# Will this change to a Trainium2 kernel pass its check?

The kernel runs 3 model parts in a row (sdxl, openelm, qwen317) on the 8 cores of one Trainium2 chip. It is written with Tile and Bass and kept as a source tree under src/, which a build step joins into one file. The check builds it, runs it in the instruction-level simulator with the race detector on, and compares the outputs with a reference. The source before the change passes.

## The change

~~~diff
--- a/src/common/consts.py
+++ b/src/common/consts.py
@@ -41,8 +41,10 @@
     for i, e in enumerate((1e-5, 1e-6)):
         s.k.eps[e] = t["epsc"][:, i:i + 1]
         dve.did(dve.eng.memset(s.k.eps[e], e))
+    for part in (t["s_wo"][64:128, 2, :], t["mixS"][64:128, 2, :]):
+        dve.did(dve.eng.memset(part, 0.0))
     dve.did(dve.eng.tensor_copy(t["ident"][:, :], t["identf"][:, :]))
-    s.finished(dve, "identf", "ident", "epsc")
+    s.finished(dve, "identf", "ident", "epsc", "s_wo", "mixS")
 def make_pairs(s):
     t, pool = s.k.t, s.pool
     identf, pair2, pair4, lanes = t["identf"], t["pair2"], t["pair4"], t["lanes2"]
--- a/src/openelm/attn.py
+++ b/src/openelm/attn.py
@@ -12,6 +12,7 @@
     scored, exps = [], []
     for j, ps in enumerate(scores):
         pe.eng.matmul(ps, t["e_qT"][:, j, :], t["kvR"][0:64, :, j, :], start=True, stop=False)
+    for ps in scores:
         scored.append(pe.did(pe.eng.matmul(ps, t["ident"][:, :], t["e_mask"][:, :], start=False, stop=True)))
     pv = t.bank("e_attn", "values").bitcast(BF16)[:, 0:384].rearrange("p (j a n) -> p j a n", j=3, a=2)
     for j in range(KEY_HEADS):
--- a/src/openelm/ffn.py
+++ b/src/openelm/ffn.py
@@ -38,10 +38,11 @@
         clear(s, t["y1R"])
         own(s, t["y0R"], t["y0"])
         s.finished(s.pool, t["y0R"], t["y0"])
+        s.dve.did(s.dve.eng.memset(t["e_hid"][64:128, len(ROWS) - 1, :], 0.0))
         banks = Banks(s, "e_ffn")
         ready = up(s, banks)
-        partial_sums(s, banks, lambda a, m: t["e_hid"][0:ROWS[a], a, 128 * m:128 * m + 128], lambda a: t["e_wdn"][0:ROWS[a], a, :],
-                     range(len(ROWS)), ready, pieces(t), (s.act, s.dve, s.act))
+        partial_sums(s, banks, lambda a, m: t["e_hid"][:, a, 128 * m:128 * m + 128], lambda a: t["e_wdn"][:, a, :], range(len(ROWS)), ready,
+                     pieces(t), (s.act, s.dve, s.act))
         s.finished(s.pe, "ident", "e_hRa", "e_hRb", "e_wg", "e_wu", "e_wdn", "e_hid")
         s.finished(s.act, "e_sil", *k.pair)
         s.finished(s.dve, "e_sil", "e_hid", *k.pair)
--- a/src/openelm/plan.py
+++ b/src/openelm/plan.py
@@ -13,7 +13,7 @@
     ("e_wo", 53248, [128, 6, 1536], BF16, "s_ag", "e_attn"),
     ("e_wg", 71680, [128, 12, 448], BF16, "s_ag", "e_ffn"),
     ("e_wu", 82432, [128, 12, 448], BF16, "s_rs", "e_ffn"),
-    ("e_wdn", 93184, [128, 4, 1536], BF16, "e_kv", "e_ffn"),
+    ("e_wdn", 93184, [128, 4, 1536], BF16, "s_ag", "e_ffn"),
     ("e_tab", 207360, [96, 4, 5, 32], F32, "s_ffn", "e_in"),
     ("e_mask", 209920, [128, 256], BF16, "s_ffn", "e_attn"),
     ("e_cs", 210688, [96, 2, 32], BF16, "s_ag", "s_ffn"),
--- a/src/openelm/tables.py
+++ b/src/openelm/tables.py
@@ -15,6 +15,8 @@
     return out
 def make(s):
     t, pool = s.k.t, s.pool
+    s.dve.did(s.dve.eng.memset(t["e_wdn"][64:128, 3, :], 0.0))
+    s.finished(s.dve, t["e_wdn"])
     pool.wait(pool, pool.did(pool.eng.iota(t["e_ik"][:], pattern=[[16, 8], [128, 2], [1, 16]], base=0, channel_multiplier=0, allow_small_or_imprecise_dtypes=True)))
     pool.did(pool.eng.tensor_scalar(out=t["e_mask"][:], in0=t["e_ik"][:], scalar1=t["e_iq"][:, 0:1], scalar2=-1e30, op0=Alu.is_gt, op1=Alu.mult))
     for kind, (g0, c) in enumerate(((0, 0), (32, 1), (32, 0), (0, 1))):
--- a/src/sdxl/attn.py
+++ b/src/sdxl/attn.py
@@ -76,8 +76,7 @@
                 continue
             for i in slots:
                 s.pe.wait(s.act, self.mixes[i])
-                rows = SLOTS[i]
-                inst = s.pe.eng.matmul(ps[:, 0:width], t["mixS"][0:rows, i, 128 * m:128 * m + 128], t["s_wo"][0:rows, i, a:a + width], start=i == 0, stop=i == 2)
+                inst = s.pe.eng.matmul(ps[:, 0:width], t["mixS"][:, i, 128 * m:128 * m + 128], t["s_wo"][:, i, a:a + width], start=i == 0, stop=i == 2)
             if slots[-1] == 2:
                 lane = (s.dve, s.act)[(n + m) % 2]
                 s.ready(lane, lane.take(s.pe, s.pe.did(inst), t[name][:, at:at + width], ps[:, 0:width]), t[name])
--- a/src/sdxl/plan.py
+++ b/src/sdxl/plan.py
@@ -50,7 +50,7 @@
     ("vr", 193280, [128, 2, 320], BF16, "s_self", "s_self"),
     ("P", 194560, [128, 4, 512], BF16, "s_self", "s_self"),
     ("PT", 198656, [128, 3, 4, 256], BF16, "s_self", "s_self"),
-    ("mixS", 52480, [128, 3, 256], BF16, "s_self", "s_self"),
+    ("mixS", 52480, [128, 3, 256], BF16, "setup", "s_self"),
     ("xr", 204800, [128, 640], BF16, "setup", "s_oproj"),
     ("mem", 111360, [128, 2048], BF16, "setup", "s_self"),
     ("memT", 115456, [128, 16, 128], BF16, "s_self", "s_self"),
~~~

## Review

The diff moves mixS to phase setup at offset 52480 and e_wdn to phase s_ag at 93184, so both may now share bytes with tiles live in those phases. Which tiles does src/sdxl/plan.py place at those offsets, and in which phases do they live?

~~~text
$ cat -n src/sdxl/plan.py | sed -n '1,80p'
1	from src.common.arena import F32, BF16
2	BANKS = {
3	    "ln1": [("turned", (0, 1, 2), ()), ("vectors", (7,), ()), ("spare", (6,), ())],
4	    "qkv": [("spare", (6,), ()), ("k", (4, 5), ()), ("v", (7, 0), ()), ("q", (1, 2), ()), ("last", (3,), ()), ("mem", (4, 5), ("k",))],
5	    "attn": [("scores", (0, 1), ()), ("turned", (2, 3), ()), ("mixed", (4, 4, 4), ()), ("spare", (7,), ()), ("product", (6,), ()),
6	             ("out0", (5, 7, 6), ("product", "spare")), ("out1", (0, 1, 3, 2), ("scores", "turned")), ("idle", (4,), ("mixed",))],
7	    "rows": [("sums", (0, 1), ()), ("spread", (2, 3, 4, 5), ()), ("vectors", (7,), ()), ("small", (2,), ("spread",)),
8	             ("turned", (3, 2), ("spread", "small")), ("spare", (6,), ())],
9	    "cross": [("keys_turned", (7, 6), ()), ("queries", (4, 5, 7), ("keys_turned",)), ("scores", (0, 1, 2), ()),
10	              ("turned", (0, 1, 2), ("scores",)), ("spare", (3,), ()), ("mixed", (6, 7, 6), ("keys_turned", "queries")), ("next", (4, 5), ("queries",))],
11	    "ffn": [("spare", (7,), ()), ("ring", tuple(range(8)), ("spare",))],
12	    "sum": [("sums", (6, 7), ()), ("spare", (4,), ())],
13	}
14	REGIONS = [
15	    ("s_wq", 0, [128, 10, 320], BF16, "setup", "s_self"),
16	    ("s_wk", 6400, [128, 10, 320], BF16, "setup", "s_self"),
17	    ("s_wv", 12800, [128, 10, 320], BF16, "setup", "s_self"),
18	    ("s_wckv", 19200, [128, 2, 16, 160], BF16, "setup", "s_self"),
19	    ("s_wo", 29440, [128, 3, 1280], BF16, "setup", "s_self"),
20	    ("opS0", 47360, [128, 1280], BF16, "s_self", "s_mix"),
21	    *((f"opS1{c}", 49920 + 1280 * i, [128, 640], BF16, "s_self", "s_mix") for i, c in enumerate("ab")),
22	    ("s_wcq", 60160, [128, 10, 1280], BF16, "setup", "s_cq"),
23	    ("s_wco", 85760, [128, 10, 1280], BF16, "setup", "s_rows"),
24	    ("s_wg", 0, [128, 10, 640], BF16, "s_mix", "s_ffn"),
25	    ("s_wu", 12800, [128, 10, 640], BF16, "s_mix", "s_ffn"),
26	    ("s_wdn", 111360, [128, 5, 1280], BF16, "s_mix", "s_ffn"),
27	    ("stl", 132352, [128, 20], F32, "s_rows", "s_rows"),
28	    ("resid", 133376, [128, 640], F32, "s_oproj", "end"),
29	    ("rows6", 166912, [2, 6, 640], BF16, "setup", "s_rows"),
30	    ("row_down", 135936, [2, 640], BF16, "setup", "e_in"),
31	    ("norm4", 161792, [128, 4, 640], BF16, "s_rows", "s_rows"),
32	    ("xg", 199680, [128, 640], F32, "s_rows", "s_rows"),
33	    ("opR", 37120, [128, 2560], BF16, "s_self", "s_oproj"),
34	    ("ckR", 141312, [128, 8, 160], BF16, "s_self", "s_rows"),
35	    ("cvR", 143872, [128, 8, 160], BF16, "s_self", "s_rows"),
36	    ("h3Ra", 146432, [128, 8, 192], BF16, "s_ag", "s_ffn"),
37	    ("h3Rb", 149504, [128, 8, 192], BF16, "s_ag", "s_ffn"),
38	    ("h3Rc", 152576, [128, 8, 256], BF16, "s_ag", "s_ffn"),
39	    ("rsRa", 156672, [128, 3840], BF16, "s_rs", "e_in"),
40	    ("rsRb", 164352, [128, 1280], BF16, "s_rs", "e_in"),
41	    ("y0R", 166912, [128, 8, 640], BF16, "s_ffn", "end"),
42	    *((f"x{j}", 156672 + 2560 * j, [128, 1280], BF16, "setup", "s_self") for j in range(2)),
43	    *((f"xn{j}", 161792 + 2560 * j, [128, 1280], BF16, "s_self", "s_self") for j in range(2)),
44	    ("st1", 132608, [128, 64], F32, "s_self", "s_self"),
45	    ("st2", 132864, [128, 30], F32, "s_self", "s_self"),
46	    ("hT", 177152, [128, 10, 256], BF16, "s_self", "s_self"),
47	    *((name, a, [128, 2, 256], BF16, "s_self", "s_self") for name, a in (("qT", 187392), ("kTo", 188928), ("kTr", 190464))),
48	    *((name, a, [64, 256], BF16, "s_self", "s_self") for name, a in (("qT2", 188416), ("kTo2", 189952), ("kTr2", 191488))),
49	    ("vo", 192000, [128, 2, 320], BF16, "s_self", "s_self"),
50	    ("vr", 193280, [128, 2, 320], BF16, "s_self", "s_self"),
51	    ("P", 194560, [128, 4, 512], BF16, "s_self", "s_self"),
52	    ("PT", 198656, [128, 3, 4, 256], BF16, "s_self", "s_self"),
53	    ("mixS", 52480, [128, 3, 256], BF16, "s_self", "s_self"),
54	    ("xr", 204800, [128, 640], BF16, "setup", "s_oproj"),
55	    ("mem", 111360, [128, 2048], BF16, "setup", "s_self"),
56	    ("memT", 115456, [128, 16, 128], BF16, "s_self", "s_self"),
57	    ("ckvS", 146432, [128, 320], BF16, "s_self", "s_mix"),
58	    ("ckT", 179712, [128, 10, 128], BF16, "s_rows", "s_rows"),
59	    ("c_xn", 182272, [128, 640], BF16, "s_rows", "s_rows"),
60	    ("h2T", 183552, [128, 10, 64], BF16, "s_rows", "s_rows"),
61	    ("cqT", 186112, [128, 10, 64], BF16, "s_rows", "s_rows"),
62	    ("cmT", 187392, [128, 10, 64], BF16, "s_rows", "s_rows"),
63	    ("cP", 194560, [128, 10, 128], BF16, "s_rows", "s_rows"),
64	    ("cPT", 197120, [128, 10, 128], BF16, "s_rows", "s_rows"),
65	    ("stc", 132864, [128, 32], F32, "s_rows", "s_rows"),
66	    ("f_xn", 177152, [128, 640], BF16, "s_rows", "s_rows"),
67	    ("h3Sab", 139776, [128, 2, 3, 64], BF16, "s_rows", "s_ag"),
68	    ("h3Sc", 140544, [128, 2, 2, 64], BF16, "s_rows", "s_ag"),
69	    ("hid", 187392, [128, 5, 512], BF16, "s_ffn", "s_ffn"),
70	    ("gel", 192512, [128, 2, 512], BF16, "s_ffn", "s_ffn"),
71	    *((f"rsS{m}", 194560 + 2560 * m, [128, 1280], BF16, "s_ffn", "s_rs") for m in range(3)),
72	    *((f"rsS3{c}", 202240 + 1280 * i, [128, 640], BF16, "s_ffn", "s_rs") for i, c in enumerate("ab")),
73	    ("y0", 204800, [128, 640], BF16, "e_in", "end"),
74	]
~~~

In src/sdxl/plan.py no setup tile covers 52480 to 54016: opS1b (51200) ends at 52480 and s_wcq starts at 60160. s_wg (12800 bytes at 0), s_wdn (111360 to 124160), and others near 93184 need the other plan; s_wco covers 85760 to 111360 until s_rows, and e_wdn now begins at s_ag. Which openelm tiles lie on 93184 to 105472, and on 52480 to 54016, and when?

~~~text
$ cat -n src/openelm/plan.py | sed -n '1,60p'
1	from src.common.arena import F32, BF16
2	BANKS = {
3	    "e_intake": [("picked", (0,), ()), ("small", (1,), ()), ("turned", (2,), ()), ("spare", (7,), ())],
4	    "e_qkv": [("products", (4, 5), ()), ("kv_turned", (3,), ()), ("q_turned", (6,), ())],
5	    "e_attn": [("scores", (0, 1, 2), ()), ("turned", (3, 4, 5), ()), ("values", (6,), ()), ("spare", (7,), ()), ("mixed", (6,), ("values",)),
6	               ("sums", (0,), ("scores",)), ("small", (1,), ("scores",)), ("rows_turned", (2,), ("scores",))],
7	    "e_ffn": [("spare", (7,), ()), ("ring", tuple(range(8)), ("spare",))],
8	    "e_sum": [("sums", (0,), ()), ("spare", (4,), ())],
9	}
10	REGIONS = [
11	    ("e_wq", 25600, [128, 12, 768], BF16, "s_ag", "e_in"),
12	    ("e_wkv", 44032, [128, 2, 12, 192], BF16, "s_ag", "e_in"),
13	    ("e_wo", 53248, [128, 6, 1536], BF16, "s_ag", "e_attn"),
14	    ("e_wg", 71680, [128, 12, 448], BF16, "s_ag", "e_ffn"),
15	    ("e_wu", 82432, [128, 12, 448], BF16, "s_rs", "e_ffn"),
16	    ("e_wdn", 93184, [128, 4, 1536], BF16, "e_kv", "e_ffn"),
17	    ("e_tab", 207360, [96, 4, 5, 32], F32, "s_ffn", "e_in"),
18	    ("e_mask", 209920, [128, 256], BF16, "s_ffn", "e_attn"),
19	    ("e_cs", 210688, [96, 2, 32], BF16, "s_ag", "s_ffn"),
20	    ("e_g", 210816, [96, 2, 64], BF16, "s_ag", "s_ffn"),
21	    ("e_iq", 211072, [128, 1], F32, "s_ag", "s_ffn"),
22	    ("e_ik", 206080, [128, 256], BF16, "s_ffn", "s_ffn"),
23	    ("kvR", 139776, [128, 8, 3, 32], BF16, "e_kv", "e_attn"),
24	    ("e_hRa", 150528, [128, 8, 192], BF16, "e_ag", "e_ffn"),
25	    ("e_hRb", 153600, [128, 8, 192], BF16, "e_ag", "e_ffn"),
26	    ("e_rsRa", 156672, [128, 1536], BF16, "e_rs", "q_in"),
27	    ("e_rsRb", 159744, [128, 1536], BF16, "e_rs", "q_in"),
28	    ("y1R", 61440, [128, 8, 384], BF16, "e_ffn", "end"),
29	    ("ste", 132352, [128, 32], F32, "e_in", "q_in"),
30	    ("e_xn", 177152, [128, 384], BF16, "e_in", "e_attn"),
31	    ("e_hT", 178176, [128, 12, 32], BF16, "e_in", "e_in"),
32	    ("e_q5", 179200, [96, 5, 64], F32, "e_in", "e_in"),
33	    ("e_tmp", 180480, [96, 4, 5, 32], F32, "e_in", "e_in"),
34	    ("e_rot", 183040, [96, 6, 64], BF16, "e_in", "e_in"),
35	    ("e_kvS", 183808, [128, 96], BF16, "e_in", "e_kv"),
36	    ("e_qT", 184064, [64, 3, 128], BF16, "e_in", "e_attn"),
37	    ("e_v", 184832, [128, 3, 2, 64], BF16, "e_attn", "e_attn"),
38	    ("e_P", 185600, [128, 3, 256], BF16, "e_attn", "e_attn"),
39	    ("e_sq", 187392, [96, 5, 64], F32, "e_in", "e_in"),
40	    ("e_PT", 187392, [128, 3, 2, 128], BF16, "e_attn", "e_attn"),
41	    ("e_mT", 188928, [128, 6, 32], BF16, "e_attn", "e_attn"),
42	    ("e_hS", 189440, [128, 12, 32], BF16, "e_attn", "e_ag"),
43	    ("e_hid", 190208, [128, 4, 256], BF16, "e_ffn", "e_ffn"),
44	    ("e_sil", 192512, [128, 2, 256], BF16, "e_ffn", "e_ffn"),
45	    ("e_rsS0", 194560, [128, 1536], BF16, "e_ffn", "e_rs"),
46	    *((f"e_rsS1{c}", 197632 + 1536 * i, [128, 768], BF16, "e_ffn", "e_rs") for i, c in enumerate("ab")),
47	    ("y1", 200704, [128, 384], BF16, "q_in", "end"),
48	]
~~~

The sdxl plan left open who else lies on the bytes, and it did not show when initialisation happens. From the consts.py hunk: what precedes the new memsets?

~~~text
$ cat -n src/common/consts.py | sed -n '1,80p'
1	import numpy as np
2	from src.common.arena import F32, BF16
3	from src.common.kernel import Alu
4	VECTORS = {"sdxl_g_a": (0, 5, 256, 2), "sdxl_b_a": (0, 5, 256, 2), "sdxl_b_gate": (1, 5, 128, 1), "sdxl_b_up": (1, 5, 128, 1),
5	           "openelm_g_a": (1, 4, 384, 3), "openelm_g_m": (1, 4, 384, 3), "qwen317_g_m": (1, 4, 512, 4)}
6	def places(group):
7	    out, a, b = {}, 0, 0
8	    for name, (g, rows, width, tiles) in VECTORS.items():
9	        if g == group:
10	            out[name] = (a, b)
11	            a, b = a + width, b + rows * tiles
12	    return out
13	REGIONS = [
14	    ("ident", 130048, [128, 128], BF16, "setup", "end"),
15	    ("pair2", 130560, [128, 128], F32, "setup", "end"),
16	    ("pair4", 131072, [128, 128], F32, "setup", "end"),
17	    ("vecs0", 131584, [128, 20], F32, "s_self", "s_self"),
18	    ("vecs1", 131680, [128, 50], F32, "s_rows", "end"),
19	    ("vstage0", 209152, [5, 512], BF16, "setup", "s_self"),
20	    ("vstage1", 206080, [5, 1536], BF16, "setup", "s_rows"),
21	    ("epsc", 211904, [128, 2], F32, "setup", "end"),
22	    ("seal_act", 133248, [1, 1], F32, "setup", "end"),
23	    ("seal_dve", 133280, [1, 1], F32, "setup", "end"),
24	    ("turnXf", 54272, [128, 128], F32, "setup", "s_self"),
25	    ("turnX", 54784, [128, 128], BF16, "setup", "s_oproj"),
26	    ("sumE", 210432, [128, 2, 2, 16], BF16, "setup", "end"),
27	    ("sumF", 130304, [128, 2, 2, 2, 16], BF16, "setup", "s_oproj"),
28	    ("sumG", 210560, [128, 32], F32, "setup", "s_self"),
29	    ("lanes2", 132096, [2, 128], BF16, "setup", "e_in"),
30	    ("identf", 211968, [128, 128], F32, "setup", "end"),
31	]
32	def identity(k):
33	    table = k.nc.inline_tensor(np.eye(128, dtype=np.float32), name="identity")
34	    return [(k.t["identf"], k.t["identf"][:, :], table[:, :])]
35	def orders_of_halves():
36	    own = np.eye(128, dtype=np.float32)
37	    return np.stack([own, own.reshape(128, 2, 2, 32)[:, :, ::-1].reshape(128, 128)])
38	def make(s):
39	    t, dve = s.k.t, s.dve
40	    s.k.eps = {}
41	    for i, e in enumerate((1e-5, 1e-6)):
42	        s.k.eps[e] = t["epsc"][:, i:i + 1]
43	        dve.did(dve.eng.memset(s.k.eps[e], e))
44	    dve.did(dve.eng.tensor_copy(t["ident"][:, :], t["identf"][:, :]))
45	    s.finished(dve, "identf", "ident", "epsc")
46	def make_pairs(s):
47	    t, pool = s.k.t, s.pool
48	    identf, pair2, pair4, lanes = t["identf"], t["pair2"], t["pair4"], t["lanes2"]
49	    n = pool.did(pool.eng.memset(lanes[:], 1.0))
50	    for sign, base in ((1, 0), (-1, 63)):
51	        pool.wait(pool, n)
52	        n = pool.did(pool.eng.affine_select(out=lanes[:], in_=lanes[:], pattern=[[sign, 128]], compare_op=Alu.is_ge, fill=0.0, base=base, channel_multiplier=-64 * sign))
53	    do = lambda inst: pool.wait(pool, pool.did(inst))
54	    do(pool.eng.tensor_tensor(out=pair2[:, 0:64], in0=identf[:, 0:64], in1=identf[:, 64:128], op=Alu.add))
55	    do(pool.eng.tensor_tensor(out=pair4[:, 0:32], in0=pair2[:, 0:32], in1=pair2[:, 32:64], op=Alu.add))
56	    do(pool.eng.tensor_scalar(out=pair2[:, 0:64], in0=pair2[:, 0:64], scalar1=0.5, scalar2=None, op0=Alu.mult))
57	    pool.did(pool.eng.tensor_copy(pair2[:, 64:128], pair2[:, 0:64]))
58	    for q in range(1, 4):
59	        pool.did(pool.eng.tensor_copy(pair4[:, 32 * q:32 * q + 32], pair4[:, 0:32]))
60	    pool.did(pool.eng.tensor_copy(t["turnX"][:], t["turnXf"][:]))
61	    sum_e, sum_f, over_g = t["sumE"], t["sumF"], t["sumG"]
62	    pool.did(pool.eng.memset(sum_e[:], 0.0))
63	    do(pool.eng.memset(sum_f[:], 0.0))
64	    do(pool.eng.tensor_tensor(out=over_g[:], in0=identf[:, 0:32], in1=identf[:, 32:64], op=Alu.add))
65	    for g in range(2, 4):
66	        do(pool.eng.tensor_tensor(out=over_g[:], in0=over_g[:], in1=identf[:, 32 * g:32 * g + 32], op=Alu.add))
67	    for i in range(2):
68	        pool.did(pool.eng.tensor_tensor(out=sum_e[:, i, i, :], in0=over_g[:, 0:16], in1=over_g[:, 16:32], op=Alu.add))
69	        pool.did(pool.eng.tensor_copy(sum_f[:, i, :, i, :], over_g[:].rearrange("p (h t) -> p h t", h=2)))
70	    s.finished(pool, identf, pair2, pair4, lanes, sum_e, sum_f, over_g, t["turnX"], t["turnXf"])
71	def make_orders(s):
72	    t, pool = s.k.t, s.pool
73	    identf = t["identf"]
74	    pool.did(pool.eng.tensor_copy(t["pickQ"][:, :].rearrange("p (q t) -> p q t", q=4), identf[:, :].rearrange("p (q e) -> p q e", q=4)[:, :, 0:16]))
75	    s.finished(pool, identf, t["pickQ"])
76	def small_loads(k, group):
77	    out, stage = [], k.t[f"vstage{group}"]
78	    for name, (a, _) in places(group).items():
79	        _, rows, width, _ = VECTORS[name]
80	        out.append((stage, stage[0:rows, a:a + width], k.ins[name].rearrange("(r n) -> r n", r=rows)))
~~~

The OpenELM plan showed e_wdn (93184 to 105472) beside e_wu ending at 93184; the diff starts e_wdn at s_ag and puts memsets of s_wo and mixS before one finished on dve. Hazards: shared bytes, memset against the weight load, PE reading before the memset, DVE or pool blocked in tables. Where in src/common are finished and own defined?

~~~text
$ grep -rnE 'e_wdn|s_wo\b|"s_wo"|mixS|e_hid|def |consts\.make|tables\.make|small_loads' src/common
src/common/quarter.py:4:def pick(s, ps, y, lanes, pieces):
src/common/quarter.py:8:def rms_turn(s, ps, n, xn, st, small, bank, eps, stage=None):
src/common/warm.py:1:def warm(s, n, stage, use="spare", cut=1):
src/common/outputs.py:3:def clear(s, *buffers):
src/common/outputs.py:7:def own(s, dst, src):
src/common/outputs.py:9:def to_rank_zero(k, name, pairs):
src/common/arena.py:6:    def __init__(self, nc, steps):
src/common/arena.py:11:    def plan_banks(self, table):
src/common/arena.py:19:    def banks(self, stage, use):
src/common/arena.py:21:    def bank(self, stage, use, i=0):
src/common/arena.py:23:    def pair_of(self, stage, use, i=0):
src/common/arena.py:27:    def place(self, name, offset, shape, dtype, first, last):
src/common/arena.py:39:    def place_all(self, table):
src/common/arena.py:42:    def __getitem__(self, name):
src/common/banks.py:2:    def __init__(self, s, stage):
src/common/banks.py:5:    def take(self):
src/common/banks.py:11:    def read(self, q, lane, n):
src/common/peers.py:4:def arms(k):
src/common/peers.py:7:def route(arm, rank, to):
src/common/stream.py:2:def tiles(w, p=128):
src/common/stream.py:4:def runs(w, groups, tiles):
src/common/stream.py:6:def in_columns(tensor, part, source, n=2):
src/common/stream.py:9:def by_row(tensor, part, source):
src/common/stream.py:12:    def __init__(self, k, loads):
src/common/stream.py:15:    def issue(self, done, steps):
src/common/stream.py:26:    def go(self, *steps, sent=()):
src/common/order.py:4:    def __init__(self, name, eng, sem):
src/common/order.py:7:    def start(self):
src/common/order.py:9:    def did(self, inst):
src/common/order.py:13:    def wait(self, lane, n=None):
src/common/order.py:18:    def copy(self, out, src, scale=None):
src/common/order.py:24:    def take(self, pe, n, out, src, scale=None):
src/common/order.py:28:    def __init__(self, k, done):
src/common/order.py:33:    def ready(self, lane, n, *tensors):
src/common/order.py:35:    def finished(self, lane, *tensors):
src/common/order.py:37:    def early(self, lane, *parts):
src/common/order.py:44:    def touch(self, bank, *tensors):
src/common/order.py:48:    def seal(self, *lanes):
src/common/order.py:50:    def close(self):
src/common/order.py:58:def section(k, name):
(81 lines in all)
~~~

The question on shared bytes and the memset order still needs the call sites. Where in the whole of src are e_wdn, s_wo, mixS and e_hid named, and who calls the make functions?

~~~text
$ grep -rnE 'e_wdn|"s_wo"|s_wo|mixS|e_hid|consts\.|tables\.|_make|import make| make\(' src
src/sdxl/attn.py:2:from src.common.consts import make_pairs
src/sdxl/attn.py:71:        self.mixes[i] = s.act.take(s.pe, self.mixed, order(t["mixS"][0:m, i, :], "m r t"), order(mp[0:m, :], "r m t"))
src/sdxl/attn.py:80:                inst = s.pe.eng.matmul(ps[:, 0:width], t["mixS"][0:rows, i, 128 * m:128 * m + 128], t["s_wo"][0:rows, i, a:a + width], start=i == 0, stop=i == 2)
src/sdxl/attn.py:119:        s.finished(s.pe, "qT", "kTo", "kTr", "qT2", "kTo2", "kTr2", "vo", "vr", "P", "PT", "ident", "mixS", "s_wo", "memT", "s_wckv")
src/sdxl/attn.py:121:        s.finished(s.act, "P", "PT", "mixS", "st2", "epsc", *k.pair)
src/sdxl/plan.py:19:    ("s_wo", 29440, [128, 3, 1280], BF16, "setup", "s_self"),
src/sdxl/plan.py:53:    ("mixS", 52480, [128, 3, 256], BF16, "s_self", "s_self"),
src/sdxl/ffn.py:2:from src.common.consts import make_orders, vec
src/sdxl/ffn.py:43:        tables.make(s)
src/sdxl/loads.py:11:    wo, dst = ins["sdxl_w_o"], t["s_wo"]
src/schedule.py:10:    for table in (consts.REGIONS, s_plan.REGIONS, e_plan.REGIONS, q_plan.REGIONS):
src/schedule.py:26:            consts.make(s)
src/schedule.py:35:        setup.burst(k, "small_tables", k.pool, tables.small_loads(k))
src/common/setup.py:8:    table = k.nc.inline_tensor(consts.orders_of_halves(), name="orders_of_halves")
src/common/setup.py:14:    return out + [(t["row_down"], t["row_down"][:], row("b_down"))] + consts.small_loads(k, 1)
src/common/setup.py:22:    burst(k, "identity", k.sp, consts.identity(k))
src/common/setup.py:23:    burst(k, "small_first", k.sp, consts.small_loads(k, 0))
src/common/consts.py:38:def make(s):
src/openelm/tables.py:16:def make(s):
src/openelm/plan.py:16:    ("e_wdn", 93184, [128, 4, 1536], BF16, "e_kv", "e_ffn"),
src/openelm/plan.py:43:    ("e_hid", 190208, [128, 4, 256], BF16, "e_ffn", "e_ffn"),
src/openelm/ffn.py:26:        done[a] = gated(s, banks, gate, up_, t["e_sil"][:, a % 2, :], done[a - 2], t["e_hid"][:, a, :], Act.Silu)
src/openelm/ffn.py:29:                       t["e_hid"][0:64, last, :], Act.Silu)
src/openelm/ffn.py:43:        partial_sums(s, banks, lambda a, m: t["e_hid"][0:ROWS[a], a, 128 * m:128 * m + 128], lambda a: t["e_wdn"][0:ROWS[a], a, :],
src/openelm/ffn.py:45:        s.finished(s.pe, "ident", "e_hRa", "e_hRb", "e_wg", "e_wu", "e_wdn", "e_hid")
src/openelm/ffn.py:47:        s.finished(s.dve, "e_sil", "e_hid", *k.pair)
src/openelm/loads.py:12:    out["e_down"] = [(t["e_wdn"], t["e_wdn"][:, 0:3, :], tiles(w[0:384, :])), (t["e_wdn"], t["e_wdn"][0:64, 3, :], w[384:448, :])]
~~~

The greps gave src/common/order.py:28-58 for finished and seal, src/sdxl/ffn.py:43 for tables.make and src/schedule.py:26 for consts.make. How does finished order a tile's release, and what are the waits of ready, early and take?

~~~text
$ cat -n src/common/order.py | sed -n '1,75p'
1	from contextlib import contextmanager
2	from concourse import mybir
3	class Lane:
4	    def __init__(self, name, eng, sem):
5	        self.name, self.eng, self.sem = name, eng, sem
6	        self.start()
7	    def start(self):
8	        self.n, self.seen = 0, {}
9	    def did(self, inst):
10	        inst.then_inc(self.sem, 1)
11	        self.n += 1
12	        return self.n
13	    def wait(self, lane, n=None):
14	        n = lane.n if n is None else n
15	        if self.seen.get(lane.name, 0) < n:
16	            self.eng.wait_ge(lane.sem, n)
17	            self.seen[lane.name] = n
18	    def copy(self, out, src, scale=None):
19	        if self.name == "act":
20	            return self.did(self.eng.copy(out, src) if scale is None else self.eng.activation(out, src, mybir.ActivationFunctionType.Copy, scale=scale))
21	        if scale is None:
22	            return self.did(self.eng.tensor_copy(out, src))
23	        return self.did(self.eng.tensor_scalar(out=out, in0=src, scalar1=scale, scalar2=None, op0=mybir.AluOpType.mult))
24	    def take(self, pe, n, out, src, scale=None):
25	        self.wait(pe, n)
26	        return self.copy(out, src, scale)
27	class Section:
28	    def __init__(self, k, done):
29	        self.k, self.done, self.last, self.sealed = k, done, [], []
30	        self.pe, self.act, self.dve, self.pool = (k.lanes[n] for n in ("pe", "act", "dve", "pool"))
31	        for lane in k.lanes.values():
32	            lane.start()
33	    def ready(self, lane, n, *tensors):
34	        self.done.setdefault((lane.sem, n), []).extend(t[:] for t in tensors)
35	    def finished(self, lane, *tensors):
36	        self.last.append((lane, [self.k.t[t] if isinstance(t, str) else t for t in tensors]))
37	    def early(self, lane, *parts):
38	        for part in parts:
39	            if lane.name == "act":
40	                lane.did(lane.eng.copy(part, self.k.t["epsc"][0:part.shape[0], 0:1]))
41	            else:
42	                lane.did(lane.eng.memset(part, 0.0))
43	        lane.wait(lane)
44	    def touch(self, bank, *tensors):
45	        for t in tensors:
46	            col = self.k.t[t][:, 0, 0:1]
47	            self.pe.eng.matmul(bank[0:1, 0:1], col, col, start=True, stop=True)
48	    def seal(self, *lanes):
49	        self.sealed += lanes
50	    def close(self):
51	        for lane in self.sealed:
52	            mark = self.k.t["seal_" + lane.name]
53	            lane.did(lane.eng.copy(mark[:], self.k.t["epsc"][0:1, 0:1]) if lane.name == "act" else lane.eng.memset(mark[:], 0.0))
54	            self.finished(lane, mark)
55	        for lane, tensors in self.last:
56	            self.ready(lane, lane.n, *tensors)
57	@contextmanager
58	def section(k, name):
59	    done = {}
60	    with k.tc.tile_critical(name=name, done=done):
61	        s = Section(k, done)
62	        yield s
63	        s.close()
~~~

The same grep named src/schedule.py as the file that places the regions and calls consts.make. In which step and after which loads do consts.make and the phases run?

~~~text
$ cat -n src/schedule.py | sed -n '1,75p'
1	from src.common import consts, setup
2	from src.common.order import section
3	from src.common.stream import Stream
4	from src.openelm import attn as e_attn, ffn as e_ffn, hand_over, loads as e_loads, plan as e_plan, qkv as e_qkv, tables
5	from src.qwen317 import ffn as q_ffn, intake as q_intake, loads as q_loads, plan as q_plan
6	from src.sdxl import attn, ffn, loads as s_loads, plan as s_plan, qkv, rows
7	STEPS = ["setup", "s_self", "s_ckv", "s_mix", "s_oproj", "s_cq", "s_rows", "s_ag", "s_ffn", "s_rs", "e_in", "e_kv", "e_attn", "e_ag", "e_ffn", "e_rs",
8	         "q_in", "q_ag", "q_ffn", "q_rs", "q_sum", "end"]
9	def plan(k):
10	    for table in (consts.REGIONS, s_plan.REGIONS, e_plan.REGIONS, q_plan.REGIONS):
11	        k.t.place_all(table)
12	    for table in (s_plan.BANKS, e_plan.BANKS, q_plan.BANKS):
13	        k.t.plan_banks(table)
14	    return Stream(k, s_loads.loads(k) | e_loads.loads(k) | q_loads.loads(k))
15	def q(what, a, b):
16	    return [f"q_{what}{i}" for i in range(a, b)]
17	def run(k):
18	    stream = plan(k)
19	    with k.tc.manual_schedule():
20	        setup.load_first(k)
21	        stream.go("x", "qkv")
22	        stream.go("ckv", "wo")
23	        setup.load_rows(k)
24	        stream.go("wcq0", "wcq1", "wco0")
25	        with section(k, "constants") as s:
26	            consts.make(s)
27	        qkv.run(k)
28	        qkv.exchange(k)
29	        with attn.exchange(k):
30	            setup.load(k)
31	            attn.run(k)
32	        stream.go("wco1", "gate", "down0", "down1", sent=["opS0", "opS1a", "opS1b", "ckvS"])
33	        rows.run(k)
34	        ffn.gather(k)
35	        setup.burst(k, "small_tables", k.pool, tables.small_loads(k))
36	        stream.go("up", "e_qkv", "e_wo", "e_gate", sent=["h3Sab"])
37	        ffn.run(k)
38	        ffn.exchange(k)
39	        hand_over.finish(k)
40	        stream.go("e_up", *q("gate", 0, 5), sent=["rsS0", "rsS1", "rsS2", "rsS3a", "rsS3b"])
41	        with e_qkv.exchange(k):
42	            hand_over.run(k)
43	        stream.go("e_down", *q("gate", 5, 7), sent=["e_kvS"])
44	        e_attn.run(k)
45	        e_ffn.gather(k)
46	        stream.go(*q("gate", 7, 8), *q("up", 0, 8), *q("down", 0, 1), sent=["e_hS"])
47	        with e_ffn.exchange(k):
48	            e_ffn.run(k)
49	        stream.go(*q("down", 1, 2), sent=["e_rsS0", "e_rsS1a", "e_rsS1b"])
50	        q_intake.run(k)
51	        q_ffn.gather(k)
52	        q_intake.own_out(k)
53	        q_intake.send_out(k)
54	        stream.go(*q("down", 2, 4), sent=["q_hS"])
55	        hand_over.store_out(k)
56	        q_intake.store_out(k)
57	        q_ffn.run(k)
58	        q_ffn.exchange(k)
59	        q_ffn.finish(k)
~~~

The grep placed the tables.make call at src/sdxl/ffn.py:43. What stands before it on DVE and pool?

~~~text
$ cat -n src/sdxl/ffn.py | sed -n '1,60p'
1	from src.common.banks import Banks
2	from src.common.consts import make_orders, vec
3	from src.common.exchange import all_gather, pieces_to_owners, send_groups
4	from src.common.fold import start_from
5	from src.common.kernel import Act
6	from src.common.matmul import accumulate, gated, partial_sums
7	from src.common.order import section
8	from src.common.outputs import clear
9	from src.common.warm import warm
10	from src.openelm import tables
11	from src.sdxl.config import HIDDEN, ROWS_SENT
12	def pieces(t):
13	    return [(m, 0, t[f"rsS{m}"]) for m in range(3)] + [(3, 0, t["rsS3a"]), (3, 640, t["rsS3b"])]
14	def up(s, banks):
15	    t, rows = s.k.t, {}
16	    for name, tiles_ in zip(("h3Ra", "h3Rb", "h3Rc"), ROWS_SENT):
17	        view = t[name][:].rearrange("p r (k m t) -> p k m r t", k=len(tiles_), m=4)
18	        rows |= {kk: view[:, i] for i, kk in enumerate(tiles_)}
19	    gates, ups, done, order = {}, {}, {-2: 0, -1: 0}, list(rows)
20	    def product(out, w, i, steps=order):
21	        if steps[0] == order[0]:
22	            out[i] = banks.take()
23	        q, ps = out[i]
24	        n = accumulate(s, ps, lambda kk: w[:, kk, 128 * i:128 * i + 128], lambda kk: rows[kk], steps,
25	                       first=steps[0] == order[0], last=steps[-1] == order[-1])
26	        if n:
27	            out[i] = q, ps, n
28	    for steps in ROWS_SENT:
29	        for i in range(HIDDEN):
30	            product(gates, t["s_wg"], i, steps)
31	    for i in range(HIDDEN):
32	        product(ups, t["s_wu"], i)
33	        done[i] = gated(s, banks, gates[i], ups[i], t["gel"][:, i % 2, :], done[i - 2], t["hid"][:, i, :], Act.Gelu_apprx_tanh,
34	                        vec(s.k, "sdxl_b_gate", i), vec(s.k, "sdxl_b_up", i))
35	    return {i: (s.dve, done[i]) for i in range(HIDDEN)}
36	def run(k):
37	    t = k.t
38	    with section(k, "sdxl_ffn") as s:
39	        s.act.eng.preload_act_table(Act.Gelu_apprx_tanh)
40	        warm(s, 12, "ffn")
41	        clear(s, t["y0R"])
42	        make_orders(s)
43	        tables.make(s)
44	        banks = Banks(s, "ffn")
45	        ready = up(s, banks)
46	        partial_sums(s, banks, lambda i, m: t["hid"][:, i, 128 * m:128 * m + 128], lambda i: t["s_wdn"][:, i, :], range(HIDDEN), ready,
47	                     pieces(t), (s.dve, s.act, s.act))
48	        s.finished(s.pe, "ident", "h3Ra", "h3Rb", "h3Rc", "s_wg", "s_wu", "s_wdn", "hid")
49	        s.finished(s.act, "gel", "vecs1", *k.pair)
50	        s.finished(s.dve, "gel", "hid", "vecs1", *k.pair)
51	def gather(k):
52	    t, flat = k.t, "p j n -> p (j n)"
53	    all_gather(k, [(t[name][:], t["h3Sab"][:, c].rearrange(flat)) for c, name in enumerate(("h3Ra", "h3Rb"))] +
54	                  [(t["h3Rc"][:], t["h3Sc"][:].rearrange("p c j n -> p (c j n)"))], apart=True)
55	def exchange(k):
56	    t = k.t
57	    send_groups(k, pieces_to_owners([(t["rsRa"], [(1280 * m, t[f"rsS{m}"]) for m in range(3)]), (t["rsRb"], [(0, t["rsS3a"]), (640, t["rsS3b"])])]))
58	def finish(s):
59	    t, p = s.k.t, s.k.t.pair_of("sum", "sums")
60	    def add(m, b, name, at):
~~~

run() calls make_orders, which writes pickQ, then tables.make in one section; pickQ was in none of the plans read, and src/schedule.py:10 also places src/qwen317/plan.py. Which tiles there, pickQ first, lie on 93184 to 105472 or 52480 to 54016, and in which phases?

~~~text
$ cat -n src/qwen317/plan.py | sed -n '1,60p'
1	from src.common.arena import F32, BF16
2	BANKS = {
3	    "q_intake": [("picked", (2,), ()), ("small", (3,), ()), ("turned", (4,), ()), ("spare", (5,), ())],
4	    "q_ffn": [("gated", (0, 1, 2, 3), ()), ("turned", (4, 5), ()), ("spare", (7,), ()), ("down", (6, 7, 0, 1), ("gated", "spare"))],
5	    "q_sum": [("sums", (2, 3), ()), ("spare", (4,), ())],
6	}
7	REGIONS = [
8	    ("q_wg", 0, [128, 16, 768], BF16, "s_rs", "q_ffn"),
9	    ("q_wu", 24576, [128, 16, 768], BF16, "e_ag", "q_ffn"),
10	    *((f"q_wdn{a}", 105472 + 12288 * a, [128, 3, 2048], BF16, "e_ag", "q_ffn") for a in range(2)),
11	    ("pickQ", 211136, [128, 64], F32, "s_ffn", "q_sum"),
12	    ("q_hR", 147456, [128, 8, 192], BF16, "q_ag", "q_ffn"),
13	    ("q_rsR", 156672, [128, 2048], BF16, "q_rs", "q_sum"),
14	    ("y2R", 53248, [128, 4, 512], BF16, "q_sum", "end"),
15	    ("q_xn", 177152, [128, 512], BF16, "q_in", "q_in"),
16	    ("q_hS", 178176, [128, 12, 16], BF16, "q_in", "q_ag"),
17	    ("q_hT", 179200, [128, 16, 128], BF16, "q_ffn", "q_ffn"),
18	    ("q_sil", 183296, [128, 2, 384], BF16, "q_ffn", "q_ffn"),
19	    ("q_hn", 184832, [128, 768], BF16, "q_ffn", "q_ffn"),
20	    ("q_hid", 187392, [128, 6, 128], BF16, "q_ffn", "q_ffn"),
21	    *((f"q_rsS{n}", 194560 + 1024 * n, [128, 512], BF16, "q_ffn", "q_rs") for n in range(4)),
22	    *((f"y2_{b}", 201728 + 512 * b, [64, 256], BF16, "q_sum", "end") for b in range(2)),
23	]
~~~

The schedule showed the wo load is issued before the constants section, and finished only adds a tile to the final count of a lane. Which bytes of mixS does act write, and what does PE wait for before it reads mixS and s_wo?

~~~text
$ cat -n src/sdxl/attn.py | sed -n '1,80p'
1	from src.common.arena import BF16
2	from src.common.consts import make_pairs
3	from src.common.exchange import around, pieces_to_owners
4	from src.common.order import section
5	from src.common.softmax import divide, exponentials, minus_max
6	from src.common.warm import warm
7	from src.sdxl import cross_kv
8	from src.sdxl.config import SLOTS
9	CHUNKS = ((("opS0", 0, 0, 512), ("opS0", 512, 512, 512), ("opS0", 1024, 1024, 256)),
10	          (("opS1a", 0, 0, 512), ("opS1a", 512, 512, 128), ("opS1b", 0, 640, 512), ("opS1b", 512, 1152, 128)))
11	class Heads:
12	    def __init__(self, s):
13	        self.s = s
14	        self.exp, self.norm, self.turned, self.put, self.mixes = {}, {}, {}, {}, {}
15	    def cols(self, u):
16	        st = self.s.k.t["st2"]
17	        return st[:, 3 * u:3 * u + 1], st[:, 3 * u + 1:3 * u + 2], st[:, 3 * u + 2:3 * u + 3]
18	    def scores(self, u):
19	        s, t = self.s, self.s.k.t
20	        hd, j = u // 2, u % 2
21	        i, rows, cols = hd // 2, slice(64 * (hd % 2), 64 * (hd % 2) + 64), slice(128 * j, 128 * j + 128)
22	        q, *keys = (t[x][:] for x in ("qT2", "kTo2", "kTr2")) if hd == 4 else (t[x][rows, i, :] for x in ("qT", "kTo", "kTr"))
23	        ps, (nmax, tot, _) = t.bank("attn", "scores", u % 2), self.cols(u)
24	        if u > 1:
25	            s.pe.wait(s.act, self.exp[u - 2])
26	        for half in range(2):
27	            inst = s.pe.eng.matmul(ps[:, 256 * half:256 * half + 256], q[:, cols], keys[half], start=True, stop=True)
28	        n = minus_max(s, s.pe.did(inst), ps, nmax)
29	        if u >= 4:
30	            s.act.wait(s.pe, self.turned[u - 4])
31	        self.exp[u] = exponentials(s, n, [ps], [t["P"][:, u % 4, :]], nmax, tot)
32	    def normalize(self, u):
33	        _, tot, inv = self.cols(u)
34	        self.norm[u] = divide(self.s, self.exp[u], [self.s.k.t["P"][:, u % 4, :]], tot, inv)
35	    def turn(self, u):
36	        s, t, hd, j = self.s, self.s.k.t, u // 2, u % 2
37	        pt = t.bank("attn", "turned", hd % 2).bitcast(BF16).rearrange("p (k n) -> p k n", k=4)
38	        s.pe.wait(s.dve, self.norm[u])
39	        if hd >= 2:
40	            s.pe.wait(*self.put[hd - 2])
41	        for kt in range(4):
42	            inst = s.pe.eng.transpose(pt[:, kt, 128 * j:128 * j + 128], t["P"][:, u % 4, 128 * kt:128 * kt + 128], t["ident"][:, :])
43	        self.turned[u] = s.pe.did(inst)
44	        if hd == 4:
45	            lane, cols = (s.act, s.dve)[j], slice(128 * j, 128 * j + 128)
46	            n = lane.take(s.pe, self.turned[u], t["PT"][:, 2, :, cols], pt[:, :, cols])
47	            if j:
48	                self.put[hd] = lane, n
49	            else:
50	                s.pe.wait(lane, n)
51	        elif j:
52	            lane = s.dve if hd % 2 else s.act
53	            if hd >= 2:
54	                lane.wait(s.pe, self.mixed)
55	            self.put[hd] = lane, lane.take(s.pe, self.turned[u], t["PT"][:, hd % 2], pt)
56	    def mix(self, i):
57	        s, t, m = self.s, self.s.k.t, SLOTS[i]
58	        heads = range(2 * i, 2 * i + m // 64)
59	        for hd in heads:
60	            s.pe.wait(*self.put[hd])
61	        if i:
62	            s.pe.wait(s.act, self.mixes[i - 1])
63	        mp = t.bank("attn", "mixed", i)[:, 0:256]
64	        for kt in range(4):
65	            v = (t["vo"], t["vr"])[kt // 2][:, kt % 2, :]
66	            for hd in heads:
67	                p = 64 * (hd % 2)
68	                inst = s.pe.eng.matmul(mp[p:p + 64, :], v[:, 64 * hd:64 * hd + 64], t["PT"][:, (0, 1, 0, 1, 2)[hd], kt, :], start=kt == 0, stop=kt == 3)
69	        self.mixed = s.pe.did(inst)
70	        order = lambda ap, axes: ap.rearrange(f"p ({axes}) -> p r m t", r=8, m=2)
71	        self.mixes[i] = s.act.take(s.pe, self.mixed, order(t["mixS"][0:m, i, :], "m r t"), order(mp[0:m, :], "r m t"))
72	    def project(self, m, slots, only=range(4)):
73	        s, t = self.s, self.s.k.t
74	        for n, (ps, (name, at, a, width)) in enumerate(zip(t.banks("attn", f"out{m}"), CHUNKS[m])):
75	            if n not in only:
76	                continue
77	            for i in slots:
78	                s.pe.wait(s.act, self.mixes[i])
79	                rows = SLOTS[i]
80	                inst = s.pe.eng.matmul(ps[:, 0:width], t["mixS"][0:rows, i, 128 * m:128 * m + 128], t["s_wo"][0:rows, i, a:a + width], start=i == 0, stop=i == 2)
~~~

The section run() in src/sdxl/ffn.py showed that no other wait of DVE precedes tables.make beyond what the section brings. The diff widens the e_hid and e_wdn reads: on which lane and count is the last block of e_hid finished, and is the new memset below it?

~~~text
$ cat -n src/openelm/ffn.py | sed -n '1,55p'
1	from src.common.banks import Banks
2	from src.common.exchange import all_gather, around, pieces_to_owners
3	from src.common.kernel import Act
4	from src.common.matmul import gated, partial_sums
5	from src.common.order import section
6	from src.common.outputs import clear, own
7	from src.common.warm import warm
8	from src.openelm.config import KT, OWN, ROWS, TOKENS
9	def up(s, banks):
10	    t, half, last = s.k.t, KT // 2, len(ROWS) - 1
11	    h = [t[name][:].rearrange("p r (i m t) -> p i m r t", i=half, m=2) for name in ("e_hRa", "e_hRb")]
12	    inside = [[(0, w, 128 * a)] for a in range(last) for w in ("e_wg", "e_wu")] + [[(0, "e_wg", 384), (64, "e_wu", 384)]]
13	    taken = [banks.take() for _ in inside]
14	    def product(b, steps):
15	        n = 128 // len(inside[b])
16	        for i in steps:
17	            for p, w, col in inside[b]:
18	                inst = s.pe.eng.matmul(taken[b][1][p:p + n, 0:TOKENS], t[w][:, 3 * (i % 4) + i // 4, col:col + n], h[i // half][:, i % half],
19	                                       start=i == 0, stop=i == KT - 1)
20	        return s.pe.did(inst) if steps[-1] == KT - 1 else None
21	    for b in range(len(inside)):
22	        product(b, range(half))
23	    done = {-2: 0, -1: 0}
24	    for a in range(last):
25	        gate, up_ = ((taken[b][0], taken[b][1][:, 0:TOKENS], product(b, range(half, KT))) for b in (2 * a, 2 * a + 1))
26	        done[a] = gated(s, banks, gate, up_, t["e_sil"][:, a % 2, :], done[a - 2], t["e_hid"][:, a, :], Act.Silu)
27	    (q, ps), n = taken[-1], product(len(inside) - 1, range(half, KT))
28	    done[last] = gated(s, banks, (q, ps[0:64, 0:TOKENS], n), (q, ps[64:128, 0:TOKENS], n), t["e_sil"][64:128, last % 2, :], done[last - 2],
29	                       t["e_hid"][0:64, last, :], Act.Silu)
30	    return {a: (s.dve, done[a]) for a in range(last + 1)}
31	def pieces(t):
32	    return [(0, 0, t["e_rsS0"]), (1, 0, t["e_rsS1a"]), (1, 768, t["e_rsS1b"])]
33	def run(k):
34	    t = k.t
35	    with section(k, "openelm_ffn") as s:
36	        s.act.eng.preload_act_table(Act.Silu)
37	        warm(s, 16, "e_ffn")
38	        clear(s, t["y1R"])
39	        own(s, t["y0R"], t["y0"])
40	        s.finished(s.pool, t["y0R"], t["y0"])
41	        banks = Banks(s, "e_ffn")
42	        ready = up(s, banks)
43	        partial_sums(s, banks, lambda a, m: t["e_hid"][0:ROWS[a], a, 128 * m:128 * m + 128], lambda a: t["e_wdn"][0:ROWS[a], a, :],
44	                     range(len(ROWS)), ready, pieces(t), (s.act, s.dve, s.act))
45	        s.finished(s.pe, "ident", "e_hRa", "e_hRb", "e_wg", "e_wu", "e_wdn", "e_hid")
46	        s.finished(s.act, "e_sil", *k.pair)
47	        s.finished(s.dve, "e_sil", "e_hid", *k.pair)
48	def gather(k):
49	    t, src, half = k.t, k.t["e_hS"][:].rearrange("p k n -> p (k n)"), KT // 2 * OWN
50	    all_gather(k, [(t["e_hRa"][:], src[:, 0:half]), (t["e_hRb"][:], src[:, half:])], apart=True)
51	def exchange(k):
52	    t = k.t
53	    return around(k, pieces_to_owners([(t["e_rsRa"], [(0, t["e_rsS0"])]), (t["e_rsRb"], [(0, t["e_rsS1a"]), (768, t["e_rsS1b"])])]))
54	def finish(s):
55	    t, pe = s.k.t, s.pe
~~~

The lines showed pickQ at 211136, so clear of both ranges; mixS[0:m, i] written by act with m from SLOTS; and the last block of e_hid ready on dve. The earlier grep named src/sdxl/loads.py:11 for s_wo. Which partitions and slots does the wo load write, and does any rank's part meet s_wo[64:128, 2]?

~~~text
$ cat -n src/sdxl/loads.py | sed -n '1,40p'
1	from src.common.stream import in_columns, runs, tiles
2	from src.sdxl.config import KT_MEM
3	from src.sdxl.cross_kv import RUN
4	def loads(k):
5	    t, ins = k.t, k.ins
6	    out = {"x": [(t[f"x{j}"], t[f"x{j}"][:, :], ins["sdxl_x"][128 * j:128 * j + 128, :]) for j in range(2)]}
7	    out["qkv"] = [(t["s_w" + n], t["s_w" + n][:].rearrange("p (g j) n -> p g j n", j=2), runs(ins["sdxl_w_" + n], 5, 2)) for n in "kvq"]
8	    out["ckv"] = [(t["mem"], t["mem"][:], ins["sdxl_mem"][:, :])]
9	    out["ckv"] += [(t["s_wckv"], t["s_wckv"][:, i].rearrange("p (g j) n -> p g j n", j=RUN), runs(ins[n], KT_MEM // RUN, RUN))
10	                   for i, n in enumerate(("sdxl_w_ck", "sdxl_w_cv"))]
11	    wo, dst = ins["sdxl_w_o"], t["s_wo"]
12	    out["wo"] = [(dst, dst[:, 0:2, :], tiles(wo[0:256, :])), (dst, dst[0:64, 2, :], wo[256:320, :])]
13	    for n in ("cq", "co"):
14	        w, dst = tiles(ins["sdxl_w_" + n]), t["s_w" + n]
15	        for i in range(2):
16	            out[f"w{n}{i}"] = [(dst, dst[:, 5 * i:5 * i + 5, :], w[:, 5 * i:5 * i + 5, :])]
17	    for n in ("gate", "up"):
18	        dst, w = t["s_w" + n[0]], tiles(ins["sdxl_w_" + n])
19	        out[n] = [(dst, dst[:, 5 * i:5 * i + 5, :], w[:, 5 * i:5 * i + 5, :]) for i in range(2)]
20	    for i, load in enumerate(in_columns(t["s_wdn"], t["s_wdn"][:], tiles(ins["sdxl_w_down"]))):
21	        out[f"down{i}"] = [load]
22	    return out
~~~

The wo load fills s_wo[:, 0:2] and s_wo[0:64, 2], so it does not meet s_wo[64:128, 2]. Shared bytes are closed by the four plans. The waits that Tile places between sections were not read and stay open. Does the changed kernel pass the check?

## Verdict

1. The change widens the last contraction block from 64 to 128 partitions in two products, zeroes the added halves, starts mixS and e_wdn earlier, and splits a PE loop in src/openelm/attn.py.
2. Shared bytes: mixS covers 52480 + 3*256*2 = 54016. opS1b ends at 52480 and turnXf starts at 54272. e_wdn covers 93184 + 4*1536*2 = 105472. e_wu ends at 93184, s_wco ends its life in s_rows, q_wdn0 starts at 105472, and pickQ lies at 211136. No overlap is found in the four plans.
3. Memset against load: src/sdxl/loads.py:12 writes s_wo[0:64, 2]; src/openelm/loads.py:12 writes e_wdn[0:64, 3]. The memsets take 64:128. act writes mixS[0:m, i]; its slot 2 holds one head, likely 64 rows.
4. e_hid: the memset is on DVE before up(), and the last block is ready on DVE at a later count (src/openelm/ffn.py:28-30), which PE likely waits for in partial_sums. gated writes 0:64 only.
5. Order between sections: finished on DVE reports s_wo, mixS and e_wdn at its last count. Tile's waits for PE, act and the queues were not read, so this is open, likely sound. The wo load is issued first and e_down later, so no cycle shows.
6. Attention: the score matmuls use banks 0, 1, 2, two to a bank, so splitting the loop likely changes no accumulation.
7. Heaviest risk is step 5; it likely comes out ordered.

Forecast: passes.

## The check

~~~text
tile_stack_sdxl_openelm_qwen317.py: 41 modules, 1757 lines
Relative error of output 0 in the simulator: 4.892e-03
Relative error of output 1 in the simulator: 6.225e-03
Relative error of output 2 in the simulator: 7.336e-03
1 passed
~~~

## What the pass rests on

The check passed; the four plans held no overlap. Still unread is how PE waits for the zeros in e_hid[64:128, 3]: src/openelm/ffn.py issues that memset before up() and hands over done[a] counts of dve. Which waits does partial_sums put before the product that reads each block?

~~~text
$ grep -rnE . src/common/matmul.py
1:from src.common.kernel import Alu
2:def accumulate(s, ps, lhs, rhs, steps, first=True, last=True, ready=None):
3:    steps = list(steps)
4:    for i in steps:
5:        if ready:
6:            s.pe.wait(*ready[i])
7:        inst = s.pe.eng.matmul(ps, lhs(i), rhs(i), start=first and i == steps[0], stop=last and i == steps[-1])
8:    return s.pe.did(inst) if last else None
9:def gated(s, banks, gate, up, tmp, free, out, func, gate_bias=None, up_bias=None):
10:    act, dve, (gq, gp, g), (uq, up_, u) = s.act, s.dve, gate, up
11:    act.wait(s.pe, g)
12:    act.wait(dve, free)
13:    a = act.did(act.eng.activation(tmp, gp, func, **({} if gate_bias is None else dict(bias=gate_bias))))
14:    dve.wait(s.pe, u)
15:    dve.wait(act, a)
16:    if up_bias is None:
17:        n = dve.did(dve.eng.tensor_tensor(out=out, in0=up_, in1=tmp, op=Alu.mult))
18:    else:
19:        n = dve.did(dve.eng.scalar_tensor_tensor(out=out, in0=up_, scalar=up_bias, in1=tmp, op0=Alu.add, op1=Alu.mult))
20:    if banks:
21:        banks.read(gq, act, a)
22:        banks.read(uq, dve, n)
23:    return n
24:def partial_sums(s, banks, lhs, w, steps, ready, pieces, lanes):
25:    for m, c0, out in pieces:
26:        used = {}
27:        for n, a in enumerate(range(0, out.shape[-1], 512)):
28:            width = min(512, out.shape[-1] - a)
29:            q, ps = banks.take()
30:            c = accumulate(s, ps[:, 0:width], lambda i: lhs(i, m), lambda i: w(i)[:, c0 + a:c0 + a + width], steps, ready=ready)
31:            lane = lanes[n % len(lanes)]
32:            used[lane.name] = banks.read(q, lane, lane.take(s.pe, c, out[:, a:a + width], ps[:, 0:width]))
33:        for lane, c in used.values():
34:            s.ready(lane, c, out)
~~~

The answer: accumulate makes PE wait for ready[i], here done[i] on dve, before each block, so a memset issued before up() is covered by done[3] and one issued later is not. What does the check report when DVE issues that memset after the partial sums?

The widened down product reads e_hid[64:128, 3]. DVE zeroes those bytes before up(), so done[3], the count that PE waits for in accumulate, is above the count of the memset. With the memset after partial_sums, PE reads the bytes before they are written through e_hid. The last take of DVE waits for the last product, so the memset follows the reads and this order leaves no race. The reads should meet bytes last written through another tensor, likely hid of the sdxl section, which covers 187392 to 192512.

~~~diff
--- a/src/openelm/ffn.py
+++ b/src/openelm/ffn.py
@@ -38,11 +38,11 @@
         clear(s, t["y1R"])
         own(s, t["y0R"], t["y0"])
         s.finished(s.pool, t["y0R"], t["y0"])
-        s.dve.did(s.dve.eng.memset(t["e_hid"][64:128, len(ROWS) - 1, :], 0.0))
         banks = Banks(s, "e_ffn")
         ready = up(s, banks)
         partial_sums(s, banks, lambda a, m: t["e_hid"][:, a, 128 * m:128 * m + 128], lambda a: t["e_wdn"][:, a, :], range(len(ROWS)), ready,
                      pieces(t), (s.act, s.dve, s.act))
+        s.dve.did(s.dve.eng.memset(t["e_hid"][64:128, len(ROWS) - 1, :], 0.0))
         s.finished(s.pe, "ident", "e_hRa", "e_hRb", "e_wg", "e_wu", "e_wdn", "e_hid")
         s.finished(s.act, "e_sil", *k.pair)
         s.finished(s.dve, "e_sil", "e_hid", *k.pair)
~~~

Bad read: the run should stop at a matmul in src/common/matmul.py:7, reached from the OpenELM partial sums, whose read of e_hid meets bytes last written through another tensor or never written.

~~~text
tile_stack_sdxl_openelm_qwen317.py: 41 modules, 1757 lines
E   concourse.bass_interp.WorkerFailure: Worker process crashed during simulation: 1 (exit code 1), 2 (exit code 1), 3 (exit code 1), 4 (exit code 1), 5 (exit code 1), 6 (exit code 1), 7 (exit code 1), 8 (exit code 1)
E   Worker 1 raised RuntimeError: Attempt to read data for sbuf tensor timed_kernel/e_hid_212 (id: 125) accessed memory that's potentially conflicting with
E     - timed_kernel/hid_172 (debug: Some(OpDebugInfo(OpDebugInfoData { op_name: None, tensorizer_id: None, filename: Some("tile_stack_sdxl_openelm_qwen317.py"), lineno: Some(41), bass_funcname: Some("common_arena__Arena.place"), kernel_name: Some("test_tile_stack_sdxl_openelm_qwen317:timed_kernel"), 
E    [len(self.mem_ids) = 150]
E   caused by RuntimeError: in instruction I-4633: OpDebugInfo(OpDebugInfoData { op_name: None, tensorizer_id: None, filename: Some("tile_stack_sdxl_openelm_qwen317.py"), lineno: Some(523), bass_funcname: Some("common_matmul__accumulate"), kernel_name: Some("test_tile_stack_sdxl_openelm_qwen317:timed_kernel"), 
E   (The other workers' errors are in this exception's `raised`, and on stderr.)
1 failed
~~~

## Why

In the changed src/openelm/ffn.py, DVE issues the memset of e_hid[64:128, 3] before up(), so its count on DVE's semaphore is below done[3]. In src/common/matmul.py, accumulate makes PE wait for ready[i], here done[i], before each block's matmul. That version passed. With the memset moved after partial_sums, worker 1's read of e_hid, at a matmul in accumulate, met bytes potentially conflicting with hid. The runs isolate neither the zeros in s_wo, mixS and e_wdn, nor the earlier starts of mixS and e_wdn, nor the split loop in src/openelm/attn.py. In these runs, the down product held when the e_hid rows it read were written through e_hid at or below the DVE counts PE awaited, and failed when half of block 3 was written after the partial sums.

Read before the verdict: src/sdxl/plan.py:1-80, src/openelm/plan.py:1-60, src/common/consts.py:1-80, src/common/order.py:1-75, src/schedule.py:1-75, src/sdxl/ffn.py:1-60, src/qwen317/plan.py:1-60, src/sdxl/attn.py:1-80, src/openelm/ffn.py:1-55, src/sdxl/loads.py:1-40.
